# Will this change to a Trainium2 kernel pass its check?

The kernel runs 3 model parts in a row (internvit, dcn, santa) on the 8 cores of one Trainium2 chip. It is written with Tile and Bass and kept as a source tree under src/, which a build step joins into one file. The check builds it, runs it in the instruction-level simulator with the race detector on, and compares the outputs with a reference. The source before the change passes.

## The change

~~~diff
--- a/src/common/exchange.py
+++ b/src/common/exchange.py
@@ -11,9 +11,9 @@
     def gather(self, out, mine, pattern):
         sem = self._sem()
         return sem, self.cc.remote_dma_broadcast_einops(out, mine, remote_sem=sem, repeat=pattern)
-    def gather_shared(self, shared, out, mine):
-        self.landed(self.gather(shared[:, :, :], mine, "R p c -> S p R c"), shared[:, :, :])
-        self.tc.nc.sync.dma_start(out=out, in_=shared.rearrange("p r c -> p (r c)"))
+    def meet(self, flags, flag):
+        sem, inc = self.gather(flags[:], flag[:], "R p c -> S p R c")
+        self.cc.wait_inc(sem, inc, acquire=[flags[:]], block_collective=True)
     def swap(self, out, mine, pattern):
         sem = self._sem()
         return sem, self.cc.remote_dma_broadcast_einops(out, mine, remote_sem=sem, rearrange=pattern)
--- a/src/dcn/config.py
+++ b/src/dcn/config.py
@@ -5,5 +5,5 @@
 def loads(ins):
     rows = lambda n: ins[N + n].rearrange("(k p) c -> p k c", p=128)
     out = [(n, [(rows("w_" + n), (16, 256))]) for n in ("c0", "d1", "c1")]
-    return out + [("d23", [(rows("w_d2"), (16, 128)), (rows("w_d3"), (8, 256))])]
+    return out + [("d23", [(rows("w_d2"), (2, 1024)), (rows("w_d3"), (8, 256))])]
 
--- a/src/dcn/cross0.py
+++ b/src/dcn/cross0.py
@@ -9,31 +9,69 @@
     return f.pe.tick(ins)
 def four(ap):
     return ap.rearrange("p (r q) -> p r q", r=4)
+class HalfCross:
+    def __init__(self, k, f, d, h, free):
+        self.k, self.f, self.d, self.free, self.i = k, f, d, free, "AB".index(h)
+        for n in ("x1", "x1h", "h1", "d2p"):
+            setattr(self, n, getattr(d, n + h))
+        self.rhs = lambda j: d.yT[:, 4 * self.i : 4 * self.i + 4, j, :]
+        self.z = [k.arena.pp[2][:, j, :].rearrange("p (m q) -> p m q", m=2) for j in range(2)]
+    def cross(self, own):
+        k, f, d, nc = self.k, self.f, self.d, self.k.nc
+        f.pe.wait(self.free[0])
+        m = product(k, f, self.z[0], k.stream.view("c0"), self.rhs, 8)
+        f.dve.wait(m, own)
+        for j in range(2):
+            ins = nc.vector.scalar_tensor_tensor(four(self.x1[:, j, :]), four(self.z[0][:, j, :]), d.bc0[:, j : j + 1], d.own[:, 4 * self.i : 4 * self.i + 4, j, :], ALU.add, ALU.mult)
+            self.crossed = f.dve.tick(ins)
+            f.act.wait(self.crossed)
+            xm = f.act.tick(nc.scalar.copy(self.x1h[:, j, :], self.x1[:, j, :]))
+        f.finish(xm, self.x1, self.x1h)
+    def deep(self, const):
+        k, f, nc = self.k, self.f, self.k.nc
+        f.pe.wait(self.free[1])
+        m = product(k, f, self.z[1], k.stream.view("d1"), self.rhs, 8)
+        f.act.wait(m, const)
+        for j in range(2):
+            ins = nc.scalar.activation(self.h1[:, j, :], self.z[1][:, j, :], ACT.Relu, bias=k.tail.col(cfg.N + "b_d1", j))
+        self.hidden = f.act.tick(ins)
+    def share(self):
+        k, f, nc, pp = self.k, self.f, self.k.nc, self.k.arena.pp
+        w = k.stream.view("d23", 0)
+        f.pe.wait(self.hidden, *self.free[2:])
+        self.out = []
+        for g in range(4):
+            bank = pp[g // 2][:, g % 2, :].rearrange("p (m q) -> p m q", m=2)
+            for m in range(2):
+                c = (2 * g + m) * P
+                for j in range(2):
+                    ins = nc.tensor.matmul(bank[:, m, :], w[:, j, c : c + P], self.h1[:, j, :], start=j == 0, stop=j == 1)
+            self.shared = f.pe.tick(ins)
+            lane, copy = ((f.dve, nc.vector.tensor_copy), (f.act, nc.scalar.copy))[g % 2]
+            lane.wait(self.shared)
+            self.out.append(lane.tick(copy(self.d2p[:, 2 * g : 2 * g + 2, :], bank)))
+        for m in self.out[2:]:
+            f.finish(m, self.d2p)
+        f.finish(self.shared, self.h1)
 def run(k, d):
     nc, pp = k.nc, k.arena.pp
     with k.flows.section("dcn_cross0") as f:
         const = weights.columns(k, f, d, pp[0][:, 0, :].bitcast(BF16))
         f.dve.wait(const)
         own = f.dve.tick(nc.vector.tensor_copy(d.own[:], d.yT[:, :, bass.ds((k.pid % 4) * 2, 2), :]))
-        wc, wd = k.stream.view("c0"), k.stream.view("d1")
-        marks = []
-        for i, h in enumerate("AB"):
-            x1, x1h, h1 = (getattr(d, n + h) for n in ("x1", "x1h", "h1"))
-            zc, zd = (pp[j][:, i, :].rearrange("p (m q) -> p m q", m=2) for j in (2, 1))
-            rhs = lambda j: d.yT[:, 4 * i : 4 * i + 4, j, :]
-            z = product(k, f, zc, wc, rhs, 8)
-            f.dve.wait(z, own)
-            for m in range(2):
-                ins = nc.vector.scalar_tensor_tensor(four(x1[:, m, :]), four(zc[:, m, :]), d.bc0[:, m : m + 1], d.own[:, 4 * i : 4 * i + 4, m, :], ALU.add, ALU.mult)
-                f.act.wait(f.dve.tick(ins))
-                xm = f.act.tick(nc.scalar.copy(x1h[:, m, :], x1[:, m, :]))
-            f.finish(xm, x1, x1h)
-            z = product(k, f, zd, wd, rhs, 8)
-            f.act.wait(z, const)
-            for m in range(2):
-                ins = nc.scalar.activation(h1[:, m, :], zd[:, m, :], ACT.Relu, bias=k.tail.col(cfg.N + "b_d1", m))
-            hm = f.act.tick(ins)
-            f.finish(hm, h1)
-        f.finish(hm, pp[0], pp[1], pp[2], d.own, d.bc0, d.bb, d.bn, d.bd3, d.pk2, d.cols2, k.c.ident)
-        f.finish(z, d.yT, k.stream.slot("c0"), k.stream.slot("d1"))
+        a = HalfCross(k, f, d, "A", [None, None, const])
+        a.cross(own)
+        a.deep(const)
+        b = HalfCross(k, f, d, "B", [a.crossed, a.hidden])
+        b.cross(own)
+        a.share()
+        b.deep(const)
+        b.free += a.out
+        b.share()
+        f.finish(b.hidden, pp[2])
+        for m in b.out[2:]:
+            f.finish(m, pp[0], pp[1])
+        f.finish(b.crossed, d.own, d.bc0, d.bb, d.bn, d.bd3, d.pk2, d.cols2, pp[2])
+        f.finish(b.hidden, d.yT, k.stream.slot("c0"), k.stream.slot("d1"))
+        f.finish(b.shared, k.stream.slot("d23"), k.c.ident)
 
--- a/src/dcn/cross1.py
+++ b/src/dcn/cross1.py
@@ -5,39 +5,40 @@
     nc, pp = k.nc, k.arena.pp
     with k.flows.section("dcn_cross1") as f:
         nc.scalar.preload_act_table_set(LOG_EXP)
-        w1, w2 = k.stream.view("c1"), k.stream.view("d23", 0)
         for i, h in enumerate("AB"):
-            x1, x2, xp, st, h2, x1all, h1all = (getattr(d, n + h) for n in ("x1", "x2", "xp", "st", "h2", "x1all", "h1all"))
-            z1 = pp[0][:, i, :].rearrange("p (m q) -> p m q", m=2)
-            z = product(k, f, z1, w1, lambda j: x1all[:, j // 2, j % 2, :], 16)
+            x1, x2, xp, st, h2, x1all, d2got = (getattr(d, n + h) for n in ("x1", "x2", "xp", "st", "h2", "x1all", "d2got"))
+            z1 = pp[2][:, i, :].rearrange("p (m q) -> p m q", m=2)
+            z = product(k, f, z1, k.stream.view("c1"), lambda j: x1all[:, j // 2, j % 2, :], 16)
             f.finish(z, x1all)
             f.dve.wait(z)
             for m in range(2):
                 t = f.dve.tick(nc.vector.scalar_tensor_tensor(four(x2[:, m, :]), four(z1[:, m, :]), k.tail.col(cfg.N + "b_c1", m), d.own[:, 4 * i : 4 * i + 4, m, :], ALU.add, ALU.mult))
             f.dve.wait(t)
             xm = f.dve.tick(nc.vector.tensor_add(x2[:], x2[:], x1[:]))
-            z2, turn = pp[1][:, i, 0:256], pp[2][:, i, :].rearrange("p (b c) -> p b c", b=2)
-            for j in range(16):
-                if j == 12:
-                    f.pe.wait(xm)
-                    for b in range(2):
-                        for m in range(2):
-                            ins = nc.tensor.transpose(turn[:, b, m * P : (m + 1) * P], x2[:, m, b * P : (b + 1) * P], k.c.identf[:])
-                    tm = f.pe.tick(ins)
-                ins = nc.tensor.matmul(z2, w2[:, j, :], h1all[:, j // 2, j % 2, :], start=j == 0, stop=j == 15)
-            z = f.pe.tick(ins)
-            f.finish(z, h1all)
+            z2, turn = pp[1][:, i, 0:256], pp[0][:, i, :].rearrange("p (b c) -> p b c", b=2)
+            for r in range(8):
+                ins = nc.tensor.matmul(z2, k.c.ident[:], d2got[:, r, :], start=r == 0, stop=r == 7)
+            s = f.pe.tick(ins)
+            f.finish(s, d2got)
+            f.act.wait(s)
+            hm = f.act.tick(nc.scalar.activation(h2[:], z2, ACT.Relu, bias=k.tail.col(cfg.N + "b_d2", 0)))
+            f.finish(hm, h2)
+            f.pe.wait(xm)
+            for b in range(2):
+                for m in range(2):
+                    ins = nc.tensor.transpose(turn[:, b, m * P : (m + 1) * P], x2[:, m, b * P : (b + 1) * P], k.c.identf[:])
+            tm = f.pe.tick(ins)
             f.dve.wait(tm)
             for b in range(2):
                 ins = nc.vector.bn_stats(st[:, b, :], turn[:, b, :])
             sm = f.dve.tick(ins)
             f.finish(sm, st)
-            f.act.wait(z)
-            hm = f.act.tick(nc.scalar.activation(h2[:], z2, ACT.Relu, bias=k.tail.col(cfg.N + "b_d2", 0)))
-            f.finish(hm, h2)
             f.act.wait(tm, sm)
             pm = f.act.tick(nc.scalar.copy(xp[:], turn))
             f.finish(pm, xp, x1, x2)
-        f.finish(pm, pp[0], pp[1], pp[2], d.own, d.cols2)
-        f.finish(tm, k.c.identf, k.stream.slot("c1"), k.stream.slot("d23"))
+        f.finish(pm, pp[0], d.own, d.cols2)
+        f.finish(hm, pp[1])
+        f.finish(xm, pp[2])
+        f.finish(tm, k.c.identf, k.c.ident)
+        f.finish(z, k.stream.slot("c1"))
 
--- a/src/dcn/plan.py
+++ b/src/dcn/plan.py
@@ -23,6 +23,8 @@
     "rsA": ([2], F32, 77568),
     "rsB": ([2], F32, 77600),
     "bc0": ([2], F32, 77728),
+    "flag": ([1], F32, 77760),
+    "flags": ([8, 1], F32, 76256),
     "h1B": ([2, 256], BF16, 77824),
     "h2allA": ([8, 256], BF16, 79872),
     "h2allB": ([8, 256], BF16, 83968),
@@ -30,8 +32,10 @@
 OVER_UP = {
     "x1allA": ([8, 2, 256], BF16, 0),
     "x1allB": ([8, 2, 256], BF16, 8192),
-    "h1allA": ([8, 2, 256], BF16, 16384),
-    "h1allB": ([8, 2, 256], BF16, 24576),
+    "d2gotA": ([8, 256], BF16, 16384),
+    "d2gotB": ([8, 256], BF16, 20480),
+    "d2pA": ([8, 256], BF16, 24576),
+    "d2pB": ([8, 256], BF16, 28672),
 }
 OVER_C0 = {
     "x2A": ([2, 256], F32, 0),
--- a/src/internvit/mlp.py
+++ b/src/internvit/mlp.py
@@ -30,7 +30,7 @@
         f.finish(b.carried, m.rsB, m.cB, m.x2B, v.xb, m.db)
         f.finish(up.out[3], pp[0], pp[1])
         share(k, f, m, "A", pp[2], down(k, f, m, pp[2], up.out), b.carried, 0)
-def second_up(k, m, beside, fold):
+def second_up(k, m, beside, fold, flag):
     pp = k.arena.pp
     with k.flows.section("vit_up_b") as f:
         beside(f)
@@ -39,6 +39,8 @@
             up.part(g)
             up.gelu(g)
         fold(f)
+        f.pool.wait(up.done[3])
+        f.finish(f.pool.tick(k.nc.gpsimd.memset(flag[:], 1.0)), flag)
         d = down(k, f, m, pp[3], up.out, range(8))
         f.finish(d, m.hid, pp[3], *(k.stream.slot(f"down{j}") for j in range(2)))
         f.finish(up.done[3], m.hB, *(k.stream.slot(f"up{j}") for j in range(4)))
--- a/src/main.py
+++ b/src/main.py
@@ -15,7 +15,7 @@
         spec["dcn_w_" + n] = COLS
         spec["dcn_b_" + n] = VEC
     spec.update(internvit_w_up=(None, "hbm"), internvit_b_up=("hbm",), internvit_w_down=("hbm", None))
-    spec.update(dcn_g_n=VEC, dcn_b_n=VEC)
+    spec.update(dcn_g_n=VEC, dcn_b_n=VEC, dcn_w_d2=(ALL8, None))
     spec.update(santa_w_up=COLS, santa_b_up=VEC, santa_w_down=(ALL8, None), santa_b_down=VEC)
     return spec
 def tile_stack_internvit_dcn_santa_kernel(tc, ins, outs):
--- a/src/schedule.py
+++ b/src/schedule.py
@@ -26,7 +26,6 @@
     more += [(s, over("rows2", splan.ROWS_Y1, 8, 2)), (s, over("rows3", splan.ROWS_Y2, 10))]
     for layer, tensors in more:
         vars(layer).update(vars(tensors))
-    d.shared = {n + h: k.nc.dram_tensor(f"all_{n}{h}", [P, 8, 512], BF16, addr_space="Shared") for n in ("x1", "h1") for h in "AB"}
     k.early = Pack(k, vit.EARLY, v.pk0, v.cols0, v.cols0b)
     k.late = Pack(k, vit.LATE, v.pk1, v.cols1, v.cols1b)
     k.tail = Pack(k, dcn.COLUMNS + santa.COLUMNS, d.pk2, d.cols2)
@@ -46,7 +45,7 @@
         rows(o[0:P, :].rearrange("p (r c) -> p r c", r=8), s.every2[:])
         rows(o[P:192, :].rearrange("p (r c) -> p r c", r=8), s.every3[0:64])
 def arrivals(v, m, d, s):
-    return [v.mrall, v.gotA, v.gotB, *(getattr(m, n + h) for n in "hg" for h in "AB"), d.yT, *d.shared.values(), d.stallA, d.stallB, d.h2allA, d.h2allB, s.st3all, s.yall, s.every0, s.every1, s.got0, s.got1, s.every2, s.every3]
+    return [v.mrall, v.gotA, v.gotB, *(getattr(m, n + h) for n in "hg" for h in "AB"), d.yT, d.flags, d.x1allA, d.d2gotA, d.x1allB, d.d2gotB, d.stallA, d.stallB, d.h2allA, d.h2allB, s.st3all, s.yall, s.every0, s.every1, s.got0, s.got1, s.every2, s.every3]
 def pair(line, out, mine):
     line.landed(line.to_sibling(out, mine), out)
 def run(k):
@@ -66,12 +65,12 @@
         pair(line, m.gA[:], m.sA[:])
         vmlp.total(k, m, "A")
         line.landed(line.gather(d.yT[:], m.y0A[:], "R p k j -> S p R k j"), d.yT[:])
-        vmlp.second_up(k, m, lambda f: weights.load_rows(k, f, d, (s.bd, santa.N + "b_down")), lambda f: weights.fold(k, f))
+        vmlp.second_up(k, m, lambda f: weights.load_rows(k, f, d, (s.bd, santa.N + "b_down")), lambda f: weights.fold(k, f), d.flag)
+        line.meet(d.flags, d.flag)
         cross0.run(k, d)
         for h in "AB":
-            for n in ("x1", "h1"):
-                t, src = getattr(d, f"{n}all{h}"), getattr(d, ("x1h" if n == "x1" else n) + h)
-                line.gather_shared(d.shared[n + h], t[:].rearrange("p r m c -> p (r m c)"), src[:].rearrange("p m c -> p (m c)"))
+            line.landed(line.gather(getattr(d, "x1all" + h)[:], getattr(d, "x1h" + h)[:], "R p m c -> S p R m c"), getattr(d, "x1all" + h)[:])
+            line.landed(line.swap(getattr(d, "d2got" + h)[:], getattr(d, "d2p" + h)[:], "R p s c -> s p R c"), getattr(d, "d2got" + h)[:])
         vmlp.second_down(k, m)
         pair(line, m.gB[:], m.sB[:])
         vmlp.total(k, m, "B")
~~~

## Review

Nothing has been printed yet beyond the change itself, which swaps a shared DRAM gather for a flag collective called meet plus direct gathers and swaps. How does src/schedule.py order the sections, arrivals and tile placement around second_up, cross0 and cross1?

~~~text
$ cat -n src/schedule.py | sed -n '1,80p'
1	from types import SimpleNamespace
2	from src.common import consts
3	from src.common.params import Pack
4	from src.common.types import BF16, P
5	from src.dcn import config as dcn
6	from src.dcn import cross0, cross1, finish, weights
7	from src.dcn import plan as dplan
8	from src.internvit import config as vit
9	from src.internvit import enter, half_b, ln1
10	from src.internvit import mlp as vmlp
11	from src.internvit import plan as vplan
12	from src.internvit.attend import Attend
13	from src.santa import config as santa
14	from src.santa import mlp as smlp
15	from src.santa import plan as splan
16	from src.santa.down import reduce
17	def setup(k):
18	    sem, ins = k.tc.alloc_semaphore, k.ins
19	    k.sems = SimpleNamespace(x=[sem(f"x{i}") for i in range(8)], own=[sem(f"own{i}") for i in range(2)], w=[sem(f"w{i}") for i in range(3)], early=sem("early"), late=sem("late"), tail=sem("tail"))
20	    consts.make(k)
21	    k.stream.plan(vit.loads(ins) + dcn.loads(ins) + santa.loads(ins), [*range(19), 0, 1, 6])
22	    place, over = k.arena.place, k.arena.over_slots
23	    v, m, d, s = place("vit", vplan.ENTER), place("mlp", vplan.MLP), place("dcn", dplan.PLACES), place("santa", splan.PLACES)
24	    more = [(d, place("dcn2", dplan.LATER)), (d, over("dcn3", dplan.OVER_UP, 2, 4)), (d, over("dcn4", dplan.OVER_C0, 10))]
25	    more += [(s, over("santa2", splan.OVER_UP, 2, 4)), (s, over("rows0", splan.ROWS_Y0A, 11)), (s, over("rows1", splan.ROWS_Y0B, 7))]
26	    more += [(s, over("rows2", splan.ROWS_Y1, 8, 2)), (s, over("rows3", splan.ROWS_Y2, 10))]
27	    for layer, tensors in more:
28	        vars(layer).update(vars(tensors))
29	    d.shared = {n + h: k.nc.dram_tensor(f"all_{n}{h}", [P, 8, 512], BF16, addr_space="Shared") for n in ("x1", "h1") for h in "AB"}
30	    k.early = Pack(k, vit.EARLY, v.pk0, v.cols0, v.cols0b)
31	    k.late = Pack(k, vit.LATE, v.pk1, v.cols1, v.cols1b)
32	    k.tail = Pack(k, dcn.COLUMNS + santa.COLUMNS, d.pk2, d.cols2)
33	    k.pid, k.spid = k.nc.vector.partition_id(), k.nc.sync.partition_id()
34	    return v, m, d, s
35	def store(k, s, i):
36	    o = k.outs[i]
37	    rows = lambda out, in_: k.nc.sync.dma_start(out=out, in_=in_, cond=k.spid == 0)
38	    if i == 0:
39	        rows(o[0:512, :].rearrange("(b p) c -> p b c", p=P), s.y0a[:])
40	        for h in range(2):
41	            rows(o[512:1024, 512 * h : 512 * h + 512].rearrange("(r q) c -> q r c", r=8), s.every0[64 * h : 64 * h + 64])
42	    elif i == 1:
43	        for b in range(4):
44	            rows(o.rearrange("(b p) (r c) -> b p r c", p=P, r=8)[b], s.every1[:, :, b, :])
45	    else:
46	        rows(o[0:P, :].rearrange("p (r c) -> p r c", r=8), s.every2[:])
47	        rows(o[P:192, :].rearrange("p (r c) -> p r c", r=8), s.every3[0:64])
48	def arrivals(v, m, d, s):
49	    return [v.mrall, v.gotA, v.gotB, *(getattr(m, n + h) for n in "hg" for h in "AB"), d.yT, *d.shared.values(), d.stallA, d.stallB, d.h2allA, d.h2allB, s.st3all, s.yall, s.every0, s.every1, s.got0, s.got1, s.every2, s.every3]
50	def pair(line, out, mine):
51	    line.landed(line.to_sibling(out, mine), out)
52	def run(k):
53	    v, m, d, s = setup(k)
54	    pp, tiles = k.arena.pp, arrivals(v, m, d, s)
55	    att = Attend(k, v, (pp[0], pp[3]), [pp[2][:, i, :] for i in range(2)], [pp[1][:, i, :] for i in range(2)])
56	    with k.x.line(len(tiles), [t[tuple(slice(None) for _ in t.shape)] for t in tiles]) as line:
57	        ln1.statistics(k, v)
58	        line.landed(line.gather(v.mrall[:], v.mr[:], "R p c -> S p R c"), v.mrall[:])
59	        enter.run(k, v, att)
60	        line.landed(enter.to_owners(line, v.mixa, v.gotA), v.gotA[:])
61	        half_b.run(k, v, m, att)
62	        line.landed(enter.to_owners(line, v.mixb, v.gotB), v.gotB[:])
63	        pair(line, m.hA[:, 1], m.hA[:, 0])
64	        vmlp.first(k, v, m)
65	        pair(line, m.hB[:, 1], m.hB[:, 0])
66	        pair(line, m.gA[:], m.sA[:])
67	        vmlp.total(k, m, "A")
68	        line.landed(line.gather(d.yT[:], m.y0A[:], "R p k j -> S p R k j"), d.yT[:])
69	        vmlp.second_up(k, m, lambda f: weights.load_rows(k, f, d, (s.bd, santa.N + "b_down")), lambda f: weights.fold(k, f))
70	        cross0.run(k, d)
71	        for h in "AB":
72	            for n in ("x1", "h1"):
73	                t, src = getattr(d, f"{n}all{h}"), getattr(d, ("x1h" if n == "x1" else n) + h)
74	                line.gather_shared(d.shared[n + h], t[:].rearrange("p r m c -> p (r m c)"), src[:].rearrange("p m c -> p (m c)"))
75	        vmlp.second_down(k, m)
76	        pair(line, m.gB[:], m.sB[:])
77	        vmlp.total(k, m, "B")
78	        cross1.run(k, d)
79	        for h in "AB":
80	            for n, pattern in (("stall", "R p b c -> S p R b c"), ("h2all", "R p c -> S p R c")):
~~~

src/schedule.py lines 68 to 75 show the old order: yT gather, second_up, cross0, four shared gathers, second_down; line 56 sizes the line by the arrivals list. How does src/common/exchange.py number semaphores, wait on landings and release tiles, and what would meet call?

~~~text
$ cat -n src/common/exchange.py | sed -n '1,60p'
1	from contextlib import contextmanager
2	from concourse import mybir
3	from concourse.replica_groups import get_cc_xor_peer_info, get_hbm_peer
4	from src.common.types import CORES, GROUPS
5	class Line:
6	    def __init__(self, tc, cc):
7	        self.tc, self.cc, self.used = tc, cc, 0
8	    def _sem(self):
9	        self.used += 1
10	        return self.cc.sems[self.used - 1]
11	    def gather(self, out, mine, pattern):
12	        sem = self._sem()
13	        return sem, self.cc.remote_dma_broadcast_einops(out, mine, remote_sem=sem, repeat=pattern)
14	    def gather_shared(self, shared, out, mine):
15	        self.landed(self.gather(shared[:, :, :], mine, "R p c -> S p R c"), shared[:, :, :])
16	        self.tc.nc.sync.dma_start(out=out, in_=shared.rearrange("p r c -> p (r c)"))
17	    def swap(self, out, mine, pattern):
18	        sem = self._sem()
19	        return sem, self.cc.remote_dma_broadcast_einops(out, mine, remote_sem=sem, rearrange=pattern)
20	    def to_sibling(self, out, mine):
21	        sem = self._sem()
22	        for arm in self.tc.SwitchCoreId([mybir.EngineType.Pool], n=128):
23	            peer = get_hbm_peer(arm.pa)
24	            self.cc.remote_dma(out, mine, remote_sem=sem, pid=peer.peer_pid, routing_id=peer.peer_routing_id, dma_engine_mask=peer.peer_dma_mask)
25	        return sem, 16
26	    def to_first(self, slot, mine, every):
27	        sem = self._sem()
28	        route = lambda core, rank, node: get_cc_xor_peer_info(core, rank, node_id_4=node)
29	        total = sum(bin(route(r, r, 0).peer_dma_mask).count("1") for r in range(1, CORES))
30	        self.tc.nc.sync.dma_start(out=slot(0), in_=mine)
31	        for arm in self.tc.SwitchCoreId([mybir.EngineType.Pool], n=128):
32	            rank = arm.logical % CORES
33	            if rank:
34	                to = route(arm.logical, rank, arm.node_id_4)
35	                self.cc.remote_dma(slot(rank), mine, remote_sem=sem, pid=to.peer_pid, routing_id=to.peer_routing_id, dma_engine_mask=to.peer_dma_mask)
36	            else:
37	                self.cc.wait_inc(sem, total, acquire=[every[:]])
38	    def landed(self, arrival, *tiles):
39	        self.cc.wait_inc(arrival[0], arrival[1], acquire=list(tiles))
40	class Exchange:
41	    def __init__(self, k):
42	        self.k = k
43	    @contextmanager
44	    def line(self, n, outs):
45	        with self.k.tc.collective(replica_groups=GROUPS, sems=n, shared_outs=outs) as cc:
46	            yield Line(self.k.tc, cc)
~~~

The same page of src/schedule.py stopped at line 80, inside the stall and h2all gathers. What follows line 80, and which later sections reuse arrivals?

~~~text
$ cat -n src/schedule.py | sed -n '76,125p'
76	        pair(line, m.gB[:], m.sB[:])
77	        vmlp.total(k, m, "B")
78	        cross1.run(k, d)
79	        for h in "AB":
80	            for n, pattern in (("stall", "R p b c -> S p R b c"), ("h2all", "R p c -> S p R c")):
81	                t, src = getattr(d, n + h), getattr(d, n[:2] + h)
82	                line.landed(line.gather(t[:], src[:], pattern), t[:])
83	        finish.run(k, d, m, s)
84	        line.landed(line.gather(s.st3all[:], d.st3[:], "R p b c -> S p R b c"), s.st3all[:])
85	        line.landed(line.gather(s.yall[:], d.y1T[:], "R p m t -> S p R m t"), s.yall[:])
86	        line.to_first(lambda r: s.every0[:, r], m.y0r[:], s.every0)
87	        line.to_first(lambda r: s.every1[:, r], d.y1[:], s.every1)
88	        smlp.run(k, s)
89	        store(k, s, 0)
90	        store(k, s, 1)
91	        line.landed(line.swap(s.got0[:], s.part0[:], "R p s t -> s p R t"), s.got0[:])
92	        line.landed(line.swap(s.got1[:], s.part1[:], "R p s t -> s p R t"), s.got1[:])
93	        reduce(k, s, d)
94	        line.to_first(lambda r: s.every2[:, r], s.y2a[:], s.every2)
95	        line.to_first(lambda r: s.every3[0:64, r], s.y2b[0:64], s.every3)
96	        store(k, s, 2)
~~~

Lines 79 to 96 of src/schedule.py show the later gathers; from the arrivals list with 25 entries and the uses printed, counts look matched. The flag and flags bytes must not be live in other layers. Which tiles does src/internvit/plan.py place at 76256 to 76288 and at 77760 to 77764 for vit and mlp?

~~~text
$ cat -n src/internvit/plan.py | sed -n '1,75p'
1	from src.common.types import BF16, F32
2	ENTER = {
3	    "xs": ([8, 1024], BF16, 0),
4	    "xn": ([3, 1024], BF16, 16384),
5	    "xnT": ([8, 1024], BF16, 22528),
6	    "xl": ([1024], BF16, 16384),
7	    "pT": ([4, 512], BF16, 81920),
8	    "rc": ([512], F32, 86016),
9	    "wraw": ([3, 8, 128], BF16, 79872),
10	    "ws": ([3, 8, 128], BF16, 45056),
11	    "qa": ([2, 1024], BF16, 51200),
12	    "ka": ([2, 1024], BF16, 55296),
13	    "va": ([2, 8, 128], BF16, 59392),
14	    "mixa": ([512], BF16, 63488),
15	    "mixb": ([512], BF16, 64512),
16	    "gotA": ([8, 64], BF16, 65536),
17	    "gotB": ([8, 64], BF16, 66560),
18	    "xo": ([1024], BF16, 67584),
19	    "xb": ([8, 128], F32, 69632),
20	    "pk0": ([128], BF16, 73728),
21	    "pk1": ([128], BF16, 73984),
22	    "cols0": ([18], F32, 74496),
23	    "cols0b": ([18], BF16, 74592),
24	    "cols1": ([64], F32, 74656),
25	    "cols1b": ([64], BF16, 74912),
26	    "vrow": ([128], BF16, 75168),
27	    "cqk": ([2], F32, 75424),
28	    "cqs": ([1], F32, 75456),
29	    "cv": ([128], F32, 75488),
30	    "st6": ([2, 6], F32, 76000),
31	    "mr": ([2], F32, 76064),
32	    "mrall": ([8, 2], F32, 76096),
33	    "mrs": ([8, 2], F32, 76224),
34	    "mneg": ([2, 4, 72], BF16, 76512),
35	}
36	MLP = {
37	    "hA": ([2, 8, 64], BF16, 79872),
38	    "xhA": ([8, 64], BF16, 81920),
39	    "xhB": ([8, 64], BF16, 82944),
40	    "sqA": ([8, 64], BF16, 83968),
41	    "sqB": ([8, 64], BF16, 84992),
42	    "rsA": ([64], F32, 86016),
43	    "rsB": ([64], F32, 86272),
44	    "x2A": ([8, 64], F32, 40960),
45	    "cA": ([8, 64], F32, 43008),
46	    "x2B": ([8, 64], F32, 45056),
47	    "cB": ([8, 64], F32, 47104),
48	    "sA": ([8, 64], BF16, 49152),
49	    "sB": ([8, 64], BF16, 50176),
50	    "hid": ([16, 128], BF16, 51200),
51	    "y0A": ([8, 64], BF16, 59392),
52	    "y0B": ([8, 64], BF16, 60416),
53	    "y0r": ([512], BF16, 61440),
54	    "hB": ([2, 8, 64], BF16, 67584),
55	    "ob": ([8], F32, 77664),
56	    "db": ([8], F32, 77696),
57	    "gA": ([8, 64], BF16, 77824),
58	    "gB": ([8, 64], BF16, 78848),
59	}
~~~

src/internvit/plan.py shows mrs at 76224 with 64 bytes, so flags at 76256 shares its second half; flag at 77760 has no vit or mlp tile on it. Where does the library define collective, wait_inc, block_collective and shared_outs?

~~~text
$ grep -rnE 'block_collective|shared_outs|def wait_inc|def collective|def remote_dma|def tile_critical' lib/concourse
(library or docs, not printed)
~~~

The address overlap of flags with mrs is established by two plans. Which lines of src touch mrs or the Pool lane, so that the last access can be placed?

~~~text
$ grep -rnE 'mrs|\.issue\(|\.ready\(|pool\.|gpsimd|"d23"|b_d2|block_collective' src
src/internvit/norm2.py:28:        copy = nc.scalar.copy if self.helper is f.act else nc.gpsimd.tensor_copy
src/internvit/mlp.py:10:        k.stream.issue(f, "sd2", o)
src/internvit/mlp.py:49:        k.stream.issue(f, "sd3", done)
src/internvit/mlp.py:66:        f.finish(f.pool.tick(k.nc.gpsimd.tensor_tensor(y[:], c[:], g[:], ALU.add)), c, g, y)
src/internvit/plan.py:33:    "mrs": ([8, 2], F32, 76224),
src/internvit/enter.py:11:        k.stream.issue(f, "su0")
src/internvit/enter.py:55:        f.finish(norm.scaled[7], v.xs, v.mrall, v.mrs)
src/internvit/ln1.py:32:    nc.gpsimd.memset(v.va[:, 0, :, 64:128], 1.0)
src/internvit/ln1.py:33:    f.finish(f.pool.tick(nc.gpsimd.memset(v.va[:, 1, :, 0:64], 1.0)), v.va)
src/internvit/ln1.py:40:    f.dve.tick(k.nc.vector.tensor_copy(v.mrs[:], v.mrall[:]))
src/internvit/ln1.py:52:        self.scaled[b] = f.dve.tick(nc.vector.tensor_scalar(v.xn[:, b % 3, :], v.xs[:, b, :], v.mrs[:, b, 0:1], v.mrs[:, b, 1:2], ALU.subtract, ALU.mult))
src/dcn/config.py:4:COLUMNS = [N + n for n in ("b_c0", "b_c1", "b_d1", "b_d2")]
src/dcn/config.py:8:    return out + [("d23", [(rows("w_d2"), (16, 128)), (rows("w_d3"), (8, 256))])]
src/dcn/finish.py:35:        w3 = k.stream.view("d23", 1)
src/dcn/finish.py:62:        f.finish(z, d.h2allA, d.h2allB, k.stream.slot("d23"))
src/dcn/weights.py:7:        k.stream.ready(f.dve, key)
src/dcn/cross1.py:8:        w1, w2 = k.stream.view("c1"), k.stream.view("d23", 0)
src/dcn/cross1.py:36:            hm = f.act.tick(nc.scalar.activation(h2[:], z2, ACT.Relu, bias=k.tail.col(cfg.N + "b_d2", 0)))
src/dcn/cross1.py:42:        f.finish(tm, k.c.identf, k.stream.slot("c1"), k.stream.slot("d23"))
src/common/norm.py:16:    return cm, helper.tick(nc.gpsimd.tensor_tensor(sq[:], c[:], c[:], ALU.mult))
src/common/flow.py:35:        self.engines = dict(pe=nc.tensor, act=nc.scalar, dve=nc.vector, pool=nc.gpsimd, sp=nc.sync)
src/common/consts.py:15:        m = f.pool.tick(nc.gpsimd.memset(c.identf[:], 1.0))
src/common/consts.py:16:        f.pool.wait(m)
src/common/consts.py:17:        m = f.pool.tick(nc.gpsimd.affine_select(out=c.identf[:], in_=c.identf[:], compare_op=ALU.is_equal, fill=0.0, base=0, pattern=[[-1, P]], channel_multiplier=1))
~~~

ln1.py line 52 shows the last mrs reads. src/schedule.py calls second_up with a flag now; the diff shows a wait on up.done[3] before the memset. How does src/internvit/mlp.py define up.done, the users of slots up0 to up3 and the second_down section?

~~~text
$ cat -n src/internvit/mlp.py | sed -n '1,80p'
1	from src.internvit import config as cfg
2	from src.internvit.feed import Up, down
3	from src.internvit.norm2 import Half
4	from src.common.types import ALU, GELU, wide
5	def first(k, v, m):
6	    nc, pp = k.nc, k.arena.pp
7	    with k.flows.section("vit_mlp_a") as f:
8	        b = Half(k, f, v, m, "B", pp[3][:, 1, 0:128], f.pool)
9	        o = b.project(pp[3][:, 0, :].rearrange("p (k q) -> p k q", k=8))
10	        k.stream.issue(f, "sd2", o)
11	        f.finish(o, v.gotB, k.stream.slot("wo0"), k.stream.slot("wo1"))
12	        b.residual()
13	        up = Up(k, f, m, "A")
14	        up.part(0)
15	        b.mean()
16	        b.center()
17	        up.part(1)
18	        b.variance()
19	        b.finish()
20	        b.carry()
21	        nc.scalar.preload_act_table_set(GELU)
22	        for g in range(4):
23	            if g > 1:
24	                up.part(g)
25	            up.gelu(g)
26	        f.finish(up.done[3], m.hA, *(k.stream.slot(f"up{j}") for j in range(4)))
27	        f.finish(b.rsm, pp[3], k.c.eps6)
28	        f.finish(b.sqm, m.xhB)
29	        f.finish(b.varied, m.xhB, m.sqB, m.rsB, k.c.ones)
30	        f.finish(b.carried, m.rsB, m.cB, m.x2B, v.xb, m.db)
31	        f.finish(up.out[3], pp[0], pp[1])
32	        share(k, f, m, "A", pp[2], down(k, f, m, pp[2], up.out), b.carried, 0)
33	def second_up(k, m, beside, fold):
34	    pp = k.arena.pp
35	    with k.flows.section("vit_up_b") as f:
36	        beside(f)
37	        up = Up(k, f, m, "B")
38	        for g in range(4):
39	            up.part(g)
40	            up.gelu(g)
41	        fold(f)
42	        d = down(k, f, m, pp[3], up.out, range(8))
43	        f.finish(d, m.hid, pp[3], *(k.stream.slot(f"down{j}") for j in range(2)))
44	        f.finish(up.done[3], m.hB, *(k.stream.slot(f"up{j}") for j in range(4)))
45	        f.finish(up.out[3], k.late.cols, pp[0], pp[1])
46	def second_down(k, m):
47	    with k.flows.section("vit_down_b") as f:
48	        done = down(k, f, m, k.arena.pp[3], None, range(8, 16))
49	        k.stream.issue(f, "sd3", done)
50	        share(k, f, m, "B", k.arena.pp[3], done, None, 2)
51	def share(k, f, m, h, pair, done, carried, first):
52	    nc = k.nc
53	    out = pair[:].rearrange("p b (m q) -> p (b m) q", m=4)
54	    ls = wide(k.late.block(cfg.N + "ls_m", cfg.KB), cfg.OWN)
55	    c, x2, s = (getattr(m, n + h) for n in ("c", "x2", "s"))
56	    f.dve.wait(done, carried)
57	    f.finish(f.dve.tick(nc.vector.tensor_mul(s[:], out[:, :, 64:128], ls)), s)
58	    t = f.dve.tick(nc.vector.tensor_mul(c[:], out[:, :, 0:64], ls))
59	    f.dve.wait(t)
60	    o = f.dve.tick(nc.vector.tensor_add(c[:], c[:], x2[:]))
61	    f.finish(o, c, x2, pair, k.late.cols)
62	    f.finish(done, m.hid, *(k.stream.slot(f"down{j}") for j in range(first, 4)))
63	def total(k, m, h):
64	    with k.flows.section("vit_total_" + h) as f:
65	        c, g, y = (getattr(m, n + h) for n in ("c", "g", "y0"))
66	        f.finish(f.pool.tick(k.nc.gpsimd.tensor_tensor(y[:], c[:], g[:], ALU.add)), c, g, y)
~~~

The lib grep pointed to lib/concourse/tile.py line 727 for wait_inc itself. How does its docstring treat block_collective and later sends?

~~~text
$ cat -n lib/concourse/tile.py | sed -n '680,759p'
(library or docs, not printed)
~~~

A blocking wait executes on Pool and holds later sends of this collective, deadlocking if a peer needs one of those first. src/internvit/mlp.py leaves up.done to Up in the feed module it imports at line 2. Which engine and instruction does up.done[3] mark in src/internvit/feed.py, and do all up slot reads precede it?

~~~text
$ cat -n src/internvit/feed.py | sed -n '1,60p'
1	from src.internvit import config as cfg
2	from src.common.types import ACT, P
3	class Up:
4	    def __init__(self, k, f, m, half):
5	        self.k, self.f, self.m, self.done, self.out = k, f, m, {}, {}
6	        self.h = getattr(m, "h" + half)
7	        self.banks = [k.arena.pp[g // 2][:, g % 2, :].rearrange("p (m q) -> p m q", m=4) for g in range(4)]
8	    def part(self, g):
9	        k, f, nc = self.k, self.f, self.k.nc
10	        w = [k.stream.view(f"up{g // 2 * 2 + i}") for i in range(2)]
11	        for i in range(4):
12	            c = (g % 2 * 4 + i) * P
13	            for j in range(cfg.KB):
14	                ins = nc.tensor.matmul(self.banks[g][:, i, :], w[j // 4][:, j % 4, c : c + P], self.h[:, :, j, :], start=j == 0, stop=j == cfg.KB - 1)
15	        self.done[g] = f.pe.tick(ins)
16	    def gelu(self, g):
17	        f, nc = self.f, self.k.nc
18	        f.act.wait(self.done[g])
19	        for i in range(4):
20	            ins = nc.scalar.activation(self.m.hid[:, 4 * g + i, :], self.banks[g][:, i, :], ACT.Gelu_apprx_tanh, bias=self.k.late.col(cfg.N + "b_up", 4 * g + i))
21	        self.out[g] = f.act.tick(ins)
22	def down(k, f, m, pair, hid, blocks=range(16)):
23	    nc = k.nc
24	    out = pair[:].rearrange("p b (m q) -> p (b m) q", m=4)
25	    for j in blocks:
26	        w = k.stream.view(f"down{j // 4}")
27	        if hid:
28	            f.pe.wait(hid[j // 4])
29	        for i in range(8):
30	            ins = nc.tensor.matmul(out[:, i, :], w[:, j % 4, i * P : (i + 1) * P], m.hid[:, j, :], start=j == 0 and i % 4 == 0, stop=j == 15, skip_group_check=True)
31	    return f.pe.tick(ins)
~~~

feed.py line 15 ticks done on PE after the last up matmul. OVER_UP lies on slots 2 to 5 by src/schedule.py line 24. Does the vit load list give those slots to up0 to up3, and which layout does main.py give w_d2, COLS and ALL8?

~~~text
$ grep -rnE 'def loads|wo|up\{|down\{|return out|out = |out \+=|COLS|ALL8|VEC =|GROUPS|CORES =|P = 1' src
src/main.py:6:ALL8 = ("core_a", "core_b", "hbm")
src/main.py:7:COLS = (None, ALL8)
src/main.py:8:VEC = (ALL8,)
src/main.py:12:        spec["internvit_w_" + n] = COLS
src/main.py:15:        spec["dcn_w_" + n] = COLS
src/main.py:19:    spec.update(santa_w_up=COLS, santa_b_up=VEC, santa_w_down=(ALL8, None), santa_b_down=VEC)
src/internvit/config.py:13:def loads(ins):
src/internvit/config.py:15:    out = [(f"wo{j}", [(rows("w_o")[:, 4 * j : 4 * j + 4, :], (4, D))]) for j in range(2)]
src/internvit/config.py:16:    out += [(f"up{j}", [(rows("w_up")[:, 4 * (j % 2) : 4 * (j % 2) + 4, D * (j // 2) : D * (j // 2) + D], (4, D))]) for j in range(4)]
src/internvit/config.py:17:    out += [(f"down{j}", [(rows("w_down")[:, 4 * j : 4 * j + 4, :], (4, D))]) for j in range(4)]
src/internvit/config.py:18:    return out
src/internvit/norm2.py:15:        w = [k.stream.view("wo0"), k.stream.view("wo1")]
src/internvit/feed.py:5:        self.k, self.f, self.m, self.done, self.out = k, f, m, {}, {}
src/internvit/feed.py:10:        w = [k.stream.view(f"up{g // 2 * 2 + i}") for i in range(2)]
src/internvit/feed.py:24:    out = pair[:].rearrange("p b (m q) -> p (b m) q", m=4)
src/internvit/feed.py:26:        w = k.stream.view(f"down{j // 4}")
src/internvit/mlp.py:11:        f.finish(o, v.gotB, k.stream.slot("wo0"), k.stream.slot("wo1"))
src/internvit/mlp.py:26:        f.finish(up.done[3], m.hA, *(k.stream.slot(f"up{j}") for j in range(4)))
src/internvit/mlp.py:43:        f.finish(d, m.hid, pp[3], *(k.stream.slot(f"down{j}") for j in range(2)))
src/internvit/mlp.py:44:        f.finish(up.done[3], m.hB, *(k.stream.slot(f"up{j}") for j in range(4)))
src/internvit/mlp.py:53:    out = pair[:].rearrange("p b (m q) -> p (b m) q", m=4)
src/internvit/mlp.py:62:    f.finish(done, m.hid, *(k.stream.slot(f"down{j}") for j in range(first, 4)))
src/internvit/half_b.py:38:        f.finish(o, k.stream.slot("wo0"), k.stream.slot("wo1"))
src/internvit/ln1.py:48:        self.scaled, self.turned, self.out = {}, {}, {}
src/dcn/config.py:5:def loads(ins):
src/dcn/config.py:7:    out = [(n, [(rows("w_" + n), (16, 256))]) for n in ("c0", "d1", "c1")]
src/dcn/config.py:8:    return out + [("d23", [(rows("w_d2"), (16, 128)), (rows("w_d3"), (8, 256))])]
src/dcn/finish.py:36:        out = {}
src/common/arena.py:28:        out = SimpleNamespace()
src/common/arena.py:35:        return out
src/common/exchange.py:4:from src.common.types import CORES, GROUPS
src/common/exchange.py:45:        with self.k.tc.collective(replica_groups=GROUPS, sems=n, shared_outs=outs) as cc:
src/common/types.py:4:P = 128
src/common/types.py:5:CORES = 8
src/common/types.py:7:GROUPS = [list(range(CORES))]
src/santa/config.py:5:def loads(ins):
src/santa/config.py:7:    out = [(f"su{j}", [(rows("w_up")[:, 4 * j : 4 * j + 4, :], (4, 1024))]) for j in range(4)]
src/santa/config.py:8:    return out + [(f"sd{j}", [(rows("w_down")[:, 2 * j : 2 * j + 2, :], (2, 2048))]) for j in range(4)]
src/santa/up.py:45:    out = []
src/santa/up.py:54:    return out
(45 lines in all)
~~~

config.py lines 15 to 18 put up0 to up3 on slots 2 to 5, as the overlay needs. product is still unread, and the new code shares z[0] and z[1] between halves. How does product in src/dcn/cross0.py order its two groups inside one bank, and which marks did the old finish lines use?

~~~text
$ cat -n src/dcn/cross0.py | sed -n '1,42p'
1	import concourse.bass as bass
2	from src.dcn import config as cfg
3	from src.dcn import weights
4	from src.common.types import ACT, ALU, BF16, P
5	def product(k, f, bank, w, rhs, n):
6	    for m in range(2):
7	        for j in range(n):
8	            ins = k.nc.tensor.matmul(bank[:, m, :], w[:, j, m * P : (m + 1) * P], rhs(j), start=j == 0, stop=j == n - 1)
9	    return f.pe.tick(ins)
10	def four(ap):
11	    return ap.rearrange("p (r q) -> p r q", r=4)
12	def run(k, d):
13	    nc, pp = k.nc, k.arena.pp
14	    with k.flows.section("dcn_cross0") as f:
15	        const = weights.columns(k, f, d, pp[0][:, 0, :].bitcast(BF16))
16	        f.dve.wait(const)
17	        own = f.dve.tick(nc.vector.tensor_copy(d.own[:], d.yT[:, :, bass.ds((k.pid % 4) * 2, 2), :]))
18	        wc, wd = k.stream.view("c0"), k.stream.view("d1")
19	        marks = []
20	        for i, h in enumerate("AB"):
21	            x1, x1h, h1 = (getattr(d, n + h) for n in ("x1", "x1h", "h1"))
22	            zc, zd = (pp[j][:, i, :].rearrange("p (m q) -> p m q", m=2) for j in (2, 1))
23	            rhs = lambda j: d.yT[:, 4 * i : 4 * i + 4, j, :]
24	            z = product(k, f, zc, wc, rhs, 8)
25	            f.dve.wait(z, own)
26	            for m in range(2):
27	                ins = nc.vector.scalar_tensor_tensor(four(x1[:, m, :]), four(zc[:, m, :]), d.bc0[:, m : m + 1], d.own[:, 4 * i : 4 * i + 4, m, :], ALU.add, ALU.mult)
28	                f.act.wait(f.dve.tick(ins))
29	                xm = f.act.tick(nc.scalar.copy(x1h[:, m, :], x1[:, m, :]))
30	            f.finish(xm, x1, x1h)
31	            z = product(k, f, zd, wd, rhs, 8)
32	            f.act.wait(z, const)
33	            for m in range(2):
34	                ins = nc.scalar.activation(h1[:, m, :], zd[:, m, :], ACT.Relu, bias=k.tail.col(cfg.N + "b_d1", m))
35	            hm = f.act.tick(ins)
36	            f.finish(hm, h1)
37	        f.finish(hm, pp[0], pp[1], pp[2], d.own, d.bc0, d.bb, d.bn, d.bd3, d.pk2, d.cols2, k.c.ident)
38	        f.finish(z, d.yT, k.stream.slot("c0"), k.stream.slot("d1"))
~~~

cross0.py line 9 ticks product on PE. Still open are 4-byte sends and rounding of partials. Does the changed kernel pass the check?

## Verdict

1. Direct SBUF gathers replace the Shared DRAM path; d2 becomes row partials, swapped and summed.
2. Remote writes into slots 2 to 4: formerly local copies, ordered by Tile. Now Pool waits up.done[3], the PE tick after the up matmuls (feed.py 15), before writing flag; meet executes on Pool and holds later sends (tile.py 746 to 750). Closed.
3. flags overlaps mrs (plan.py 33). The mrs reads in ln1.py 52 feed attention, whose mixb swap reaches each core before its hB. Likely closed; half_b.py was not read.
4. Deadlock: hA, hB, gA and yT sends precede meet in traced order; the flag needs PE work fed by earlier sends. Closed on the lines read.
5. PSUM: z[0] waits a.crossed, z[1] a.hidden, pp[0] const, B's share a.out. Closed.
6. done marks: b.hidden follows B's last yT product.
7. Slots: 25 arrivals; 25 semaphores taken, counting flags. Closed.
8. Values: rows of w_d2 match the 256 h1 features, and column block s goes to core s. BF16 rounding of partials is open, likely tolerated.
9. Weightiest risk is item 2, and it holds. The 4-byte sends remain open.

Forecast: passes.

## The check

~~~text
tile_stack_internvit_dcn_santa.py: 34 modules, 1384 lines
Relative error of output 0 in the simulator: 2.823e-03
Relative error of output 1 in the simulator: 4.592e-03
Relative error of output 2 in the simulator: 5.191e-03
1 passed
~~~

## What the pass rests on

The check passed with relative errors of 2.823e-03, 4.592e-03 and 5.191e-03. The safety seems to rest on the wait for up.done[3] and the blocking meet. Does the race detector order accesses across cores by semaphores, or by simulated time?

~~~text
$ grep -rnE 'remote|cross.core|other core|vector clock|happens|peer' lib/concourse/race_detector.pyi
(library or docs, not printed)
~~~

That stub may leave out what the detector reports; the docs may tell more. Which documentation lines describe the race detector across cores and its treatment of a remote DMA write against a read on the receiving core?

~~~text
$ grep -rnE '[Rr]ace detector|RaceCondition|race_detect' docs
(library or docs, not printed)
~~~

The changed tree is now in src. How do the lines with the flag memset, its wait and meet read in the changed files?

~~~text
$ grep -rnE 'flag|up\.done\[3\]|block_collective' src
src/internvit/mlp.py:26:        f.finish(up.done[3], m.hA, *(k.stream.slot(f"up{j}") for j in range(4)))
src/internvit/mlp.py:33:def second_up(k, m, beside, fold, flag):
src/internvit/mlp.py:42:        f.pool.wait(up.done[3])
src/internvit/mlp.py:43:        f.finish(f.pool.tick(k.nc.gpsimd.memset(flag[:], 1.0)), flag)
src/internvit/mlp.py:46:        f.finish(up.done[3], m.hB, *(k.stream.slot(f"up{j}") for j in range(4)))
src/schedule.py:48:    return [v.mrall, v.gotA, v.gotB, *(getattr(m, n + h) for n in "hg" for h in "AB"), d.yT, d.flags, d.x1allA, d.d2gotA, d.x1allB, d.d2gotB, d.stallA, d.stallB, d.h2allA, d.h2allB, s.st3all, s.yall, s.every0, s.every1, s.got0, s.got1, s.every2, s.every3]
src/schedule.py:68:        vmlp.second_up(k, m, lambda f: weights.load_rows(k, f, d, (s.bd, santa.N + "b_down")), lambda f: weights.fold(k, f), d.flag)
src/schedule.py:69:        line.meet(d.flags, d.flag)
src/dcn/plan.py:26:    "flag": ([1], F32, 77760),
src/dcn/plan.py:27:    "flags": ([8, 1], F32, 76256),
src/common/exchange.py:14:    def meet(self, flags, flag):
src/common/exchange.py:15:        sem, inc = self.gather(flags[:], flag[:], "R p c -> S p R c")
src/common/exchange.py:16:        self.cc.wait_inc(sem, inc, acquire=[flags[:]], block_collective=True)
~~~

The grep answered the last question: mlp.py line 42 holds the wait ahead of the memset on line 43, and it occurs once. The detector stub shows engine clocks carried by remote DMAs, likely ordering by semaphores. Does the kernel still pass when the flag no longer waits for the up matmuls?

The Pool wait on up.done[3] in mlp.py line 42 makes the flag say that this core's PE has finished reading slots up0 to up3. Peers send into x1allA, x1allB, d2gotA and d2gotB, on slots 2 to 4, after meet. Without the wait the flag can leave before the PE reads end, meet no longer carries them, and a peer's x1all write into slot 2 is likely unordered with a matmul that reads up0 there. The race detector should report RaceCondition.

~~~diff
--- a/src/internvit/mlp.py
+++ b/src/internvit/mlp.py
@@ -39,7 +39,6 @@
             up.part(g)
             up.gelu(g)
         fold(f)
-        f.pool.wait(up.done[3])
         f.finish(f.pool.tick(k.nc.gpsimd.memset(flag[:], 1.0)), flag)
         d = down(k, f, m, pp[3], up.out, range(8))
         f.finish(d, m.hid, pp[3], *(k.stream.slot(f"down{j}") for j in range(2)))
~~~

A data race: the race detector raises RaceCondition between a peer's remote write into x1allA and a PE matmul that reads an up slot in the vit_up_b section. The build succeeds.

~~~text
tile_stack_internvit_dcn_santa.py: 34 modules, 1383 lines
E   concourse.bass_interp.WorkerRaceCondition: Worker process crashed during simulation: 1 (exit code 1), 2 (exit code 1), 3 (exit code 1), 4 (exit code 1), 5 (exit code 1), 7 (exit code 1), 8 (exit code 1)
E   Worker 1 raised bass_rust.RaceCondition: Multi-core race on timed_kernel/dcn3_x1allA_223: prior op issued by core 0, current op issued by core 5 (detected on core 0)
E   WRITE(timed_kernel/dcn3_x1allA_223) without proper synchronization with prior op READ(timed_kernel/ring2_96) which is core 0 PE instruction #794, but this WRITE is only synchronized with core 0 PE instructions through #759.
E   Prior Instruction I-1985 :  PE Matmult out=[dt.float32@pp0_set+512:[[1024, 128], [1, 128]]] in=[dt.bfloat16@timed_kernel/mlp_hB_181_set+128:[[1024, 128], [512, 2], [1, 64]], dt.bfloat16@timed_kernel/ring2_96_set+2560:[[4096, 128], [1, 128]]] start_tensor_calc=False stop_tensor_calc=False tile_size=(128, 128) tile_position=(0, 0)  layer=timed_kernel
E   Current Instruction I-2330 :  PL RemoteDMABroadcastHostgenTriggerAnt wait:S[pe0]>=24 out=[dt.bfloat16@timed_kernel/dcn3_x1allA_223_set:[[4096, 128], [1, 4096]]] in=[dt.bfloat16@timed_kernel/dcn_x1hA_187_set:[[512, 128], [1, 512]]] contiguous_bytes=1024 remote_sem=159 remote_sem_name=collective_8_88 local_sem_update=SyncUpdate(sync_type='semaphore', id=177, ant_name='DMAHOSTGEN1_88', update_mode='sem-add-imm', update_value=16, update_reg=None) src_stride_d=0 src_stride_i=262144 src_stride_j=0 dst_stride_s=1024 dst_stride_i=262144 dst_stride_j=0 dim_i=128 dim_j=1 dst_shared=False cce=0 cce_dtype=0 replica_group_size=8 port_peer_only=False  layer=timed_kernel
E   Prior READ AP: PhysicalAccessPattern(ap=[[4096, 128], [1, 128]], offset=2560, dtype=dt.bfloat16, dynamic_ap_info=None, memref='timed_kernel/ring2_96', memsetref='timed_kernel/ring2_96_set', shape_register=None, bass_ap=None)
E   Current WRITE AP: PhysicalAccessPattern(ap=[[4096, 128], [1, 512]], offset=2560, dtype=dt.bfloat16, dynamic_ap_info=None, memref='timed_kernel/dcn3_x1allA_223', memsetref='timed_kernel/dcn3_x1allA_223_set', shape_register=None, bass_ap=None)
E   Shadow view of prior READ:692
E   Shadow view of current WRITE:1003
E   Prior Instruction Traceback:
E     File "test_sim_stack_internvit_dcn_santa.py", line 1161, in test_tile_stack_internvit_dcn_santa
E       _rtest()
E     File "test_sim_stack_internvit_dcn_santa.py", line 867, in test_tile_stack_internvit_dcn_santa
E       _ret = tile_stack_internvit_dcn_santa_kernel(tc, ins, outs)
E     File "src/main.py:23, in tile_stack_internvit_dcn_santa_kernel
E       schedule__run(k)
E     File "src/schedule.py:68, in schedule__run
E       internvit_mlp__second_up(k, m, lambda f: dcn_weights__load_rows(k, f, d, (s.bd, santa_config__N + "b_down")), lambda f: dcn_weights__fold(k, f), d.flag)
E     File "src/internvit/mlp.py:39, in internvit_mlp__second_up
E       up.part(g)
E     File "src/internvit/feed.py:14, in part
E       ins = nc.tensor.matmul(self.banks[g][:, i, :], w[j // 4][:, j % 4, c : c + common_types__P], self.h[:, :, j, :], start=j == 0, stop=j == internvit_config__KB - 1)
E   Current Instruction Traceback:
E     File "test_sim_stack_internvit_dcn_santa.py", line 1161, in test_tile_stack_internvit_dcn_santa
E       _rtest()
E     File "test_sim_stack_internvit_dcn_santa.py", line 867, in test_tile_stack_internvit_dcn_santa
E       _ret = tile_stack_internvit_dcn_santa_kernel(tc, ins, outs)
E     File "src/main.py:23, in tile_stack_internvit_dcn_santa_kernel
E       schedule__run(k)
E     File "src/schedule.py:72, in schedule__run
E       line.landed(line.gather(getattr(d, "x1all" + h)[:], getattr(d, "x1h" + h)[:], "R p m c -> S p R m c"), getattr(d, "x1all" + h)[:])
E     File "src/common/exchange.py:13, in gather
E       return sem, self.cc.remote_dma_broadcast_einops(out, mine, remote_sem=sem, repeat=pattern)
E     File "concourse/tile.py", line 989, in remote_dma_broadcast_einops
E     File "concourse/bass.py", line 830, in remote_dma_broadcast_einops
E   (The other workers' errors are in this exception's `raised`, and on stderr.)
1 failed
~~~

## Why

In the changed kernel, peers write x1allA, x1allB, d2gotA and d2gotB straight into slots 2 to 4, which hold up weights during vit_up_b. In src/internvit/mlp.py, Pool waits for up.done[3], ticked on PE after the last up matmul, before its memset of flag; meet in src/common/exchange.py then gathers flag and waits with block_collective=True. With only that Pool wait removed, the run raised RaceCondition: core 5's write to x1allA was not synchronized with core 0's PE read of ring2. The runs do not isolate the blocking wait in meet. In these runs direct remote writes into slots 2 to 4 held with flag set after the up matmuls and meet before the sends, and raced without the Pool wait, while the source before the change held with local DMAs filling x1all and h1all.

Read before the verdict: src/schedule.py:1-80, src/common/exchange.py:1-60, src/schedule.py:76-125, src/internvit/plan.py:1-75, src/internvit/mlp.py:1-80, lib/concourse/tile.py:680-759, src/internvit/feed.py:1-60, src/dcn/cross0.py:1-42.
